# Will this change to a Trainium2 kernel pass its check?

The kernel runs 3 model parts in a row (pythia, phi, minicpm) on the 8 cores of one Trainium2 chip. It is written with Tile and Bass and kept as a source tree under src/, which a build step joins into one file. The check builds it, runs it in the instruction-level simulator with the race detector on, and compares the outputs with a reference. The source before the change passes.

## The change

~~~diff
--- a/src/common/exchange.py
+++ b/src/common/exchange.py
@@ -102,9 +102,9 @@
 def scatter_columns(exchange, name, recv, mine, arrive=True, after=None):
     exchange.broadcast(name, [(recv, mine)], after=after, rearrange="R p S n -> S p R n")
     return exchange.arrive(name, recv) if arrive else None
-def scatter_rows(exchange, name, recv, mine, each, after=None):
+def scatter_rows(exchange, name, recv, mine, each, after=None, arrive=True):
     exchange.broadcast(name, [(recv, mine)], after=after, rearrange="R (S i) f -> S (R i) f", sizes={"i": each})
-    return exchange.arrive(name, recv)
+    return exchange.arrive(name, recv) if arrive else None
 def gather_rows(exchange, name, recv, mine):
     exchange.broadcast(name, [(recv, mine)], repeat="R p f -> S (R p) f")
     return exchange.arrive(name, recv)
--- a/src/minicpm/mix.py
+++ b/src/minicpm/mix.py
@@ -52,8 +52,7 @@
     return [env.whole(name, 0)[:], env.whole(name, 1)[:, 0:P]]
 def run(env, beside, behind_mix, behind_x2):
     apply_w_uv(env)
-    send_mix(env)
-    behind_mix()
+    behind_mix(send_mix(env))
     load_tables(env, "silu")
     beside()
     clear_gate_slots(env)
--- a/src/phi/down.py
+++ b/src/phi/down.py
@@ -2,11 +2,10 @@
 from src.common.base import ALU, AX
 from src.common.evacuate import add, copy
 from src.common.partials import sum_cores
-from src.common.pipeline import copied
 from src.common.vectors import add_to_residual
 from src.common.weave import Woven
 from src.phi.attention import mix_values, transpose_p, turn_mix
-from src.phi.config import BEFORE, BEHIND, CHUNKS, CW, JT, LATE, N_CORES, NL, P, PARTS, REST, RUNS, SHARED, TOKS, TT, TW
+from src.phi.config import BEFORE, BEHIND, CHUNKS, CW, D, JT, LATE, N_CORES, NL, P, PARTS, REST, RUNS, SHARED, TOKS, TW
 from src.phi.exchanges import scatter_head, scatter_tokens, send_rows
 def part_of(c):
     return next((part, c - c0) for part, (c0, c1) in PARTS.items() if c0 <= c < c1)
@@ -34,6 +33,7 @@
     acc = [env.bank("sums0", [P, CW]) for _ in range(CHUNKS)]
     steps = [(j, c) for j in range(JT) for c in range(CHUNKS)]
     mlp = Woven([lambda j=j, c=c: hidden_products(env, acc[c][:], 0, c, j, j + 1, first=0) for j, c in steps]).run
+    prepare_residual(env, 0)
     mlp(8)
     transpose_p(env, 0)
     mlp(3)
@@ -42,23 +42,21 @@
     mix_values(env, 0)
     mlp(2)
     mix_values(env, 1)
-    prepare_residual(env)
-    env.rank(env.dve)
+    prepare_residual(env, 1)
     mlp(5)
     turn_mix(env, 0)
     mlp(4)
     turn_mix(env, 1)
     mlp()
-    partial = env.numbered("partial", 0)
     for c0, c1 in SHARED:
         rest_products(env, 0, [(acc[c][:], c) for c in range(c0, c1)], start=False)
         for c in range(c0, c1):
             mix_products(env, acc[c][:], 0, c, stop=True)
-            copy(env.dve if c % 2 else env.act, chunk(partial, c), acc[c][:])
-    add_residual(env, 0, env.dve)
-    scatter_head(env, partial)
-def chunk(tile, c):
-    return tile[:, c * CW : (c + 1) * CW]
+            take(env, 0, c, acc[c][:])
+    scatter_head(env, env.numbered("partial", 0))
+def take(env, tt, c, acc):
+    out = env.numbered("partial", tt)[:, c * CW : (c + 1) * CW]
+    return add(env.dve, out, acc, out)
 def second_tile(env, c0, c1, banks=None):
     tt, chunks, (part, _) = 1, range(c0, c1), part_of(c0)
     partial, banks = env.numbered("partial", 1), banks or [env.bank("sums1", [P, CW]) for _ in chunks]
@@ -69,13 +67,14 @@
                 rest_products(env, tt, [(bank[:], c) for bank, c in zip(banks, chunks)], start=True)
             mix_products(env, acc, tt, c)
             return hidden_products(env, acc, tt, c, 0, JT, last=JT - 1)
-        return copied(env, fill, acc, chunk(partial, c), [banks[n]])
+        return fill, lambda: [take(env, tt, c, acc)], [banks[n]]
     steps = [step(n) for n in range(len(chunks))]
     read = [env.hid, env.numbered("mixT", tt), *weights(env, part)]
-    env.pipeline.run(steps, len(steps), [env.act], [partial], name=f"phi_down_{c0}", read=read)
-def prepare_residual(env):
-    for tt in range(TT):
-        add_to_residual(env, env.total[tt][:], env.xres[:, tt, :], env.bsum[:])
+    env.pipeline.run(steps, len(steps), [env.dve], [partial], name=f"phi_down_{c0}", read=read)
+def prepare_residual(env, tt):
+    partial = env.numbered("partial", tt)
+    env.pool.memset(partial[:], 0.0)
+    add_to_residual(env, partial[:, bass.ds(env.rank(env.pool) * NL, NL)], env.xres[:, tt, :], env.bsum[:])
 def sum_head(env):
     sum_cores(env.dve, env.head[:], env.recvh[:], None, env.two[:], env.exchange.arrivals_only)
 def fold_matrices(env):
@@ -104,13 +103,11 @@
     second_tile(env, *BEFORE[1])
 def run_behind(env, bank, accs):
     second_tile(env, *BEHIND, [bank])
-    finish_tile(env, 0, accs, env.dve)
+    finish_tile(env, 0, accs, env.act)
 def run_late(env, bank):
     second_tile(env, *LATE, [bank])
-    add_residual(env, 1, env.pool)
-def add_residual(env, tt, engine):
-    own = env.numbered("partial", tt)[:, bass.ds(env.rank(engine) * NL, NL)]
-    add(engine, own, own, env.numbered("total", tt)[:])
-def send_second_tile(env):
-    scatter_tokens(env, 1)
+def send_second_tile(env, mixed):
+    scatter_tokens(env, 1, columns=slice(0, LATE[0] * CW), after=mixed, arrive=False)
+def send_last_chunk(env):
+    scatter_tokens(env, 1, columns=slice(LATE[0] * CW, D))
 
--- a/src/phi/exchanges.py
+++ b/src/phi/exchanges.py
@@ -1,6 +1,6 @@
 from src.common.exchange import scatter_columns, scatter_rows
 from src.common.handover import Rows
-from src.phi.config import FROM, N_CORES, P, RUNS, TOKS, TT
+from src.phi.config import D, FROM, N_CORES, P, RUNS, TOKS, TT
 NAMES = ("head", *(f"{what}{tt}" for what in ("sum", "out") for tt in range(TT)), "next")
 def buffers(env):
     env.rows = [Rows(env, f"rows{tt}", tt * P + first, P - first) for tt, first in enumerate(FROM)]
@@ -8,10 +8,10 @@
 def scatter_head(env, partial):
     mine = partial[0 : env.recvh.shape[0]].rearrange("p (r n) -> p r n", r=N_CORES)
     scatter_columns(env.exchange, "head", env.recvh[:], mine)
-def scatter_tokens(env, tt, after=None):
+def scatter_tokens(env, tt, columns=slice(0, D), after=None, arrive=True):
     rows = TOKS[tt] * N_CORES
-    recv, partial = env.recv[0:rows], env.numbered("partial", tt)[P - rows : P]
-    scatter_rows(env.exchange, f"sum{tt}", recv, partial, TOKS[tt], after=after)
+    recv, partial = env.recv[0:rows, columns], env.numbered("partial", tt)[P - rows : P, columns]
+    scatter_rows(env.exchange, f"sum{tt}", recv, partial, TOKS[tt], after=after, arrive=arrive)
 def send_rows(env, tt):
     rows, mine = env.rows[tt], env.numbered("mine", tt)
     parts = [mine[32 * g : 32 * g + TOKS[tt], :] for g in range(RUNS)]
--- a/src/phi/plan.py
+++ b/src/phi/plan.py
@@ -63,9 +63,7 @@
     hold(DOWN, SUMMED, mixT1=[P, 3, P]),
     hold(DOWN, DOWN, F32, inverse=[P, TT, HL]),
     hold(DOWN, TRAVEL, late=True, partial0=[P, D]),
-    hold(LAST, STORED, late=True, partial1=[P, D]),
-    hold(DOWN, DOWN, F32, total0=[P, NL]),
-    hold(DOWN, SUMMED, F32, late=True, total1=[P, NL]),
+    hold(DOWN, STORED, late=True, partial1=[P, D]),
     hold(LAST, TRAVEL, late=True, head=[HEAD, NL]),
     hold(LAST, LAST, F32, two=[HEAD, 2, NL]),
     hold(TRAVEL, SCORES, late=True, mine0=[P, TW]),
--- a/src/pythia/loads.py
+++ b/src/pythia/loads.py
@@ -6,7 +6,7 @@
     tile = env.numbered("x", i)
     return Load([tile], [(tile[:, a:b], env.ins["x"][i * P : (i + 1) * P, a:b]) for a, b in zip(edges, edges[1:])])
 def first_loads(env):
-    return [x_pieces(env, 0, (0, 1024, D)), x_pieces(env, 1, (0, SPLIT, D))]
+    return [x_pieces(env, 0, (0, 1536, D)), x_pieces(env, 1, (0, SPLIT, D))]
 def angles(env):
     tokens = lambda name: env.ins[name][:, :].rearrange("(i p) e -> p i e", p=P)
     return [Load([], [(env.angles[:, j], tokens(name)) for j, name in enumerate(("cos", "sin"))])]
--- a/src/schedule.py
+++ b/src/schedule.py
@@ -122,15 +122,19 @@
     stream.run("minicpm_gate_up_load4", gate_up([4]) + minicpm_loads.first_down_loads(three))
     minicpm_attention.run_context(three)
     enter("minicpm.mix")
+    def behind_mix(mixed):
+        stream.run("minicpm_mix_down_loads", minicpm_loads.mix_down_loads(three), exchange.mark())
+        phi_down.send_second_tile(two, mixed)
     def behind_x2():
-        phi_down.send_second_tile(two)
-        stream.run("minicpm_last_down_loads", minicpm_loads.last_down_loads(three), exchange.mark())
+        gate = exchange.mark()
+        phi_down.send_last_chunk(two)
+        stream.run("minicpm_last_down_loads", minicpm_loads.last_down_loads(three), gate)
         one.rows[2].store(one, ROW)
         two.rows[0].store(two, ROW)
     minicpm_mix.run(
         three,
         lambda: phi_down.run_late(two, three.ps[phi_plan.LATE_BANK]),
-        lambda: stream.run("minicpm_mix_down_loads", minicpm_loads.mix_down_loads(three), exchange.mark()),
+        behind_mix,
         behind_x2,
     )
     enter("minicpm.ffn")
~~~

## Review

The change splits the second token exchange of phi in two broadcasts, moves the residual into the partial tiles and drops the total tiles. The first question is how src/common/exchange.py counts sends and arrivals, and what mark and after do.

~~~text
$ cat -n src/common/exchange.py | sed -n '1,80p'
1	from contextlib import ExitStack
2	from concourse import bass
3	from src.common.base import ENG, GROUPS, N_CORES
4	from src.common.order import no_wait, wait_for
5	from src.common.routes import seats
6	class Block:
7	    def __init__(self, names, buffers, sent=1, alternate=False):
8	        self.names, self.buffers, self.sent, self.alternate = list(names), list(buffers), sent, alternate
9	class Exchange:
10	    def __init__(self, tc):
11	        self.tc, self.nc, self.stack, self.cc, self.waiting = tc, tc.nc, ExitStack(), None, ()
12	    def open(self, block):
13	        self.close()
14	        names = block.names
15	        self.cc = self.stack.enter_context(self.tc.collective(
16	            replica_groups=GROUPS, shared_outs=block.buffers, sems=len(names) + block.sent,
17	            alternate_barrier_sems=block.alternate,
18	        ))
19	        sems = list(self.cc.sems)
20	        self.sents = sems[len(names) :]
21	        self.slots = dict(zip(names, sems))
22	        self.coming, self.rooted = dict.fromkeys(names, 0), dict.fromkeys(names, 0)
23	        self.triggers, self.waiting = [], set(names)
24	        self.forget_sent()
25	    def close(self):
26	        assert not self.waiting, f"nobody waits for {sorted(self.waiting)}"
27	        self.stack.close()
28	        self.cc = None
29	    def forget_sent(self):
30	        self.sources, self.broadcasts, self.pieces = [], 0, 0
31	    @property
32	    def sent(self):
33	        return self.sents[0] if self.sents else None
34	    def settle(self, seat=None, blocking=False):
35	        assert seat or not self.pieces
36	        count = self.broadcasts * self.nc.gpsimd.remote_dma_broadcast_local_sem_inc
37	        count += self.pieces * seat.engines(seat.rank, 0) if seat and seat.rank else 0
38	        self.cc.wait_inc(self.sent, count, acquire_for_writing=self.sources, block_collective=blocking)
39	    def next_sent(self):
40	        self.sents.pop(0)
41	        self.forget_sent()
42	    def broadcast(self, name, parts, sizes=None, after=None, **word):
43	        for dst, mine in parts:
44	            self.coming[name] += self.cc.remote_dma_broadcast_einops(
45	                dst, mine, remote_sem=self.slots[name], local_sem=self.sent, sizes=sizes, **word
46	            )
47	            if after is not None:
48	                wait_for(self.tc, self.cc.last_trigger.ins, after, "goes first")
49	            self.triggers.append(self.cc.last_trigger)
50	            self.sources.append(mine)
51	            self.broadcasts += 1
52	    def mark(self):
53	        return self.nc.gpsimd.nop()
54	    def send(self, name, seat, target, pairs):
55	        to, mask = seat.chip[target], seat.mask(seat.rank, target)
56	        for dst, mine in pairs:
57	            self.cc.remote_dma(
58	                dst, mine, remote_sem=self.slots[name], local_sem=self.sent, pid=to.pnc, routing_id=to.rid,
59	                dma_engine_mask=mask,
60	            )
61	    def settle_last(self):
62	        for seat in seats(self.tc, ENG.Pool):
63	            self.settle(seat, blocking=True)
64	    def to_root(self, routes):
65	        for name, pieces, _ in routes:
66	            self.rooted[name] += len(pieces(0))
67	            self.pieces += len(pieces(0))
68	            self.sources += [mine for _, mine in pieces(0)]
69	            self.waiting.remove(name)
70	        for seat in seats(self.tc, ENG.Pool):
71	            for name, pieces, buffer in routes:
72	                if seat.rank:
73	                    self.send(name, seat, 0, pieces(seat.rank))
74	                else:
75	                    engines = sum(seat.engines(r, 0) for r in range(1, N_CORES))
76	                    self.cc.wait_inc(self.slots[name], self.rooted[name] * engines, acquire=[buffer])
77	    def to_root_fused(self, name, pieces, buffer, inc):
78	        self.waiting.remove(name)
79	        for seat in seats(self.tc, ENG.Pool):
80	            if seat.rank == 0:
~~~

Lines 42 to 51 add each broadcast to coming[name] and count it in self.broadcasts, which forget_sent resets. Lines 52 and 53 make a mark a gpsimd nop. How does arrive compute its wait?

~~~text
$ cat -n src/common/exchange.py | sed -n '77,125p'
77	    def to_root_fused(self, name, pieces, buffer, inc):
78	        self.waiting.remove(name)
79	        for seat in seats(self.tc, ENG.Pool):
80	            if seat.rank == 0:
81	                self.cc.wait_inc(self.slots[name], inc, acquire=[buffer])
82	                continue
83	            to = seat.chip[0]
84	            there = lambda dst: bass.Dst(dst, rid=to.rid, pnc=to.pnc, write_sem=self.slots[name].sem)
85	            self.cc.remote_dma_fused([
86	                bass.RemoteDMATransfer(dma_engine_mask=mask, srcs=[bass.Src(mine)], dsts=[there(dst)])
87	                for dst, mine, mask in pieces(seat.rank)
88	            ])
89	    def swap(self, name, pieces, buffer):
90	        self.waiting.remove(name)
91	        for seat in seats(self.tc, ENG.Pool):
92	            mate = seat.rank ^ 1
93	            self.send(name, seat, mate, pieces(seat.rank))
94	            self.cc.wait_inc(self.slots[name], seat.engines(mate, seat.rank), acquire=[buffer])
95	    def arrive(self, name, *buffers):
96	        self.waiting.remove(name)
97	        return self.cc.wait_inc(self.slots[name], self.coming.pop(name), acquire=list(buffers))
98	    def arrivals_only(self, reader):
99	        return no_wait(self.tc, reader, self.triggers, "the arrivals cover the data")
100	    def store(self, queue, rank, out, src, row=None):
101	        queue.dma_start(out=out, in_=src, cond=rank == 0, max_dma_last_dim=row)
102	def scatter_columns(exchange, name, recv, mine, arrive=True, after=None):
103	    exchange.broadcast(name, [(recv, mine)], after=after, rearrange="R p S n -> S p R n")
104	    return exchange.arrive(name, recv) if arrive else None
105	def scatter_rows(exchange, name, recv, mine, each, after=None):
106	    exchange.broadcast(name, [(recv, mine)], after=after, rearrange="R (S i) f -> S (R i) f", sizes={"i": each})
107	    return exchange.arrive(name, recv)
108	def gather_rows(exchange, name, recv, mine):
109	    exchange.broadcast(name, [(recv, mine)], repeat="R p f -> S (R p) f")
110	    return exchange.arrive(name, recv)
111	def gather_columns(exchange, name, recv, mine, runs):
112	    by_core = recv.rearrange("p (c r f) -> p c r f", c=runs, r=N_CORES)
113	    exchange.broadcast(name, [(by_core, mine)], repeat="R p c f -> S p c R f")
114	    return exchange.arrive(name, recv)
~~~

The order of phases decides the life of partial0 and partial1. What does src/schedule.py run around minicpm.mix, and where are the second tile and its exchange handled?

~~~text
$ cat -n src/schedule.py | sed -n '60,139p'
60	    pythia_down.section(one, 1, two.x, beside)
61	    beside.end()
62	    pythia_down.last_tile(one)
63	    enter("pythia.turn")
64	    stream.run("phi_second_loads", phi_loads.bias_loads(two) + phi_loads.v_loads(two, range(KS - 1)))
65	    pythia_down.last_tile_turn(one)
66	    enter("pythia.last")
67	    stream.run("phi_third_loads", phi_loads.v_loads(two, [KS - 1]) + phi_loads.down_loads(two, range(DOWNS[0])))
68	    pythia_down.last_tile_rest(one, lambda: phi_up.ahead(two))
69	def run_phi(program, one, two, three):
70	    enter, exchange, stream = program.arena.enter, program.exchange, program.stream
71	    enter("phi.up")
72	    beside = Beside({12: pythia_down.tail(one, two.x)})
73	    phi_up.run(two, beside)
74	    enter("phi.mid")
75	    phi_up.run_mid(two, beside)
76	    enter("phi.norm")
77	    stream.run("phi_out_loads", phi_loads.out_loads(two))
78	    phi_up.run_norm(two)
79	    enter("phi.qk")
80	    exchange.settle_last()
81	    buffers = phi_exchanges.buffers(two) + minicpm_exchanges.buffers(three)
82	    exchange.open(Block(phi_exchanges.NAMES + minicpm_exchanges.NAMES, buffers, sent=0))
83	    stream.run("minicpm_first_loads", minicpm_loads.first_loads(three))
84	    phi_qkv.run_qk(two)
85	    enter("phi.v")
86	    stream.run("minicpm_early_loads", minicpm_loads.early_loads(three))
87	    phi_qkv.run_v(two)
88	    enter("phi.down")
89	    stream.run("minicpm_cache_loads", minicpm_loads.cache_loads(three))
90	    one.rows[3].store(one, ROW)
91	    stream.run("minicpm_w_uv", minicpm_loads.w_uv(three))
92	    minicpm_queries.first_constants(three)
93	    phi_down.first_tile(two)
94	    enter("phi.last")
95	    stream.run("minicpm_w_o0", minicpm_loads.w_o(three, 0), exchange.mark())
96	    minicpm_queries.ahead(three)
97	    phi_down.run_before(two, lambda rows: hand_to_minicpm(two, three, rows))
98	def hand_to_minicpm(two, three, rows):
99	    arrived = hand_over(two, "next", three.x[:], rows.unsqueeze(1), own=(two.pool, three.xs[:].unsqueeze(1)))
100	    three.stream.run("minicpm_w_o1", minicpm_loads.w_o(three, 1), two.exchange.mark())
101	    two.exchange.store(two.sp, two.rank(two.sp), two.out[0 : three.x.shape[0], :], three.x[:], row=ROW)
102	    return arrived
103	def store_last(two, after):
104	    two.stream.wait(after)
105	    two.rows[1].store(two)
106	def run_minicpm(program, one, two, three):
107	    enter, exchange, stream = program.arena.enter, program.exchange, program.stream
108	    enter("minicpm.queries")
109	    three.by_hand()
110	    gate_up = minicpm_loads.gate_up(three)
111	    stream.run("minicpm_gate_up_load0", gate_up([0]))
112	    scratch = two.recvh[:].rearrange("p r n -> p (r n)")
113	    travelling = minicpm_queries.run(three, scratch, lambda: phi_down.fold_matrices(two))
114	    enter("minicpm.travel")
115	    stream.run("minicpm_gate_up_load1", gate_up([1, 2]), travelling)
116	    phi_down.run_behind(two, three.ps[phi_plan.BEHIND_BANK], minicpm_mix.two_banks(three, "first_rows"))
117	    minicpm_keys.early_latents(three, 0)
118	    enter("minicpm.scores")
119	    stream.run("minicpm_gate_up_load3", gate_up([3]))
120	    minicpm_attention.run_scores(three)
121	    enter("minicpm.context")
122	    stream.run("minicpm_gate_up_load4", gate_up([4]) + minicpm_loads.first_down_loads(three))
123	    minicpm_attention.run_context(three)
124	    enter("minicpm.mix")
125	    def behind_x2():
126	        phi_down.send_second_tile(two)
127	        stream.run("minicpm_last_down_loads", minicpm_loads.last_down_loads(three), exchange.mark())
128	        one.rows[2].store(one, ROW)
129	        two.rows[0].store(two, ROW)
130	    minicpm_mix.run(
131	        three,
132	        lambda: phi_down.run_late(two, three.ps[phi_plan.LATE_BANK]),
133	        lambda: stream.run("minicpm_mix_down_loads", minicpm_loads.mix_down_loads(three), exchange.mark()),
134	        behind_x2,
135	    )
136	    enter("minicpm.ffn")
137	    last_rows = lambda: phi_down.finish_tile(two, 1, minicpm_mix.two_banks(three, "last_rows"), two.act)
138	    minicpm_ffn.run(three, last_rows, lambda left: store_last(two, left))
~~~

exchange.arrive (line 97) waits for the sum of all broadcasts under a name. The first of the two sends in minicpm.mix now falls before run_late, the second after it. Hazards to settle: the wait of sum1; partial1 placed from phi.down; pipeline engines now DVE; the bf16 residual. What do the lines after sum_head in src/phi/down.py read?

~~~text
$ cat -n src/phi/down.py | sed -n '79,117p'
79	def sum_head(env):
80	    sum_cores(env.dve, env.head[:], env.recvh[:], None, env.two[:], env.exchange.arrivals_only)
81	def fold_matrices(env):
82	    for tt, tok in enumerate(TOKS):
83	        select, rows = env.numbered("select", tt), tok * N_CORES
84	        env.dve.memset(select[:], 0.0)
85	        with env.nc.allow_low_precision("sums of one-hot rows are exact"):
86	            same = env.ident[0:rows, 0:rows].rearrange("p (r t) -> p t r", t=tok)
87	            env.dve.tensor_reduce(out=select[0:rows, 0:tok], in_=same, axis=AX.X, op=ALU.add)
88	def finish_tile(env, tt, accs, engine):
89	    rows, mine, at = TOKS[tt] * N_CORES, env.numbered("mine", tt), 0
90	    recv, select = env.recv[0:rows], env.numbered("select", tt)[0:rows]
91	    for acc in accs:
92	        end = at + acc.shape[1]
93	        for g in range(RUNS):
94	            part = recv[:, g * TW + at : g * TW + end]
95	            env.exchange.arrivals_only(env.mm(acc[32 * g : 32 * g + 32, :], select, part, start=True))
96	        copy(engine, mine[:, at:end], acc)
97	        at = end
98	    send_rows(env, tt)
99	def run_before(env, hand_over):
100	    second_tile(env, *BEFORE[0])
101	    sum_head(env)
102	    arrived = hand_over(env.head[:])
103	    scatter_tokens(env, 0, after=arrived)
104	    second_tile(env, *BEFORE[1])
105	def run_behind(env, bank, accs):
106	    second_tile(env, *BEHIND, [bank])
107	    finish_tile(env, 0, accs, env.dve)
108	def run_late(env, bank):
109	    second_tile(env, *LATE, [bank])
110	    add_residual(env, 1, env.pool)
111	def add_residual(env, tt, engine):
112	    own = env.numbered("partial", tt)[:, bass.ds(env.rank(engine) * NL, NL)]
113	    add(engine, own, own, env.numbered("total", tt)[:])
114	def send_second_tile(env):
115	    scatter_tokens(env, 1)
~~~

Lines 88 to 98 of src/phi/down.py read recv under arrivals_only. The split of the columns is set by LATE[0] times CW. What are LATE, BEHIND, BEFORE, CW, D, TOKS and NL?

~~~text
$ cat -n src/phi/config.py | sed -n '1,60p'
1	from src.common.base import ALL_CORES, N_CORES, P
2	T = 256
3	TT = T // P
4	D = 2560
5	KC = 4
6	KD = D // P
7	KS = KD // KC
8	DC = P * KC
9	DOWNS = (4, 6, 10)
10	UP_CUTS = (*((k, k + 1) for k in range(4)), *((k, k + 2) for k in range(4, KD, 2)))
11	FIRST_CUTS = 5
12	MID_CUT, NORM_CUT = 7, 9
13	HEADS = 32
14	HL = HEADS // N_CORES
15	E = 80
16	ROT = 16
17	NL = HL * E
18	FL = 10240 // N_CORES
19	JT = FL // P
20	CHUNKS = 5
21	CW = D // CHUNKS
22	PARTS = {"a": (0, 3), "b": (3, 4), "c": (4, 5)}
23	REST = NL - 2 * P
24	ROWS = ("b_q", "b_k", "b_v", "b_o", "b_down")
25	SCALE = 0.111803399
26	EPS = 1e-5
27	MASKED = -1e30
28	SHARED = ((0, 2), (2, 4), (4, 5))
29	BEFORE = (0, 2), (2, 3)
30	BEHIND, LATE = (3, 4), (4, 5)
31	HEAD = 32
32	FROM = (HEAD, 0)
33	TOKS = tuple((P - first) // N_CORES for first in FROM)
34	RUNS = 4
35	TW = D // RUNS
36	def input_shard_spec():
37	    by_column, by_entry = (None, ALL_CORES), (ALL_CORES,)
38	    return {
39	        "w_q": by_column, "b_q": by_entry,
40	        "w_k": by_column, "b_k": by_entry,
41	        "w_v": by_column, "b_v": by_entry,
42	        "w_o": (ALL_CORES, None), "b_o": by_entry,
43	        "w_up": by_column, "b_up": by_entry,
44	        "w_down": (ALL_CORES, None), "b_down": by_entry,
45	    }
~~~

The split is at column 4 x 512 = 2048 of D = 2560, and NL is 320. What does src/common/pipeline.py order by itself, with env.dve and take in place of env.act and copied?

~~~text
$ cat -n src/common/pipeline.py | sed -n '1,80p'
1	from src.common.evacuate import copy
2	def copied(env, fill, acc, out, tiles):
3	    return fill, lambda: [copy(env.act, out, acc)], tiles
4	class Pipeline:
5	    def __init__(self, tc):
6	        self.tc = tc
7	        self.full, self.free = tc.alloc_semaphore("pipeline_full"), tc.alloc_semaphore("pipeline_free")
8	    def alone(self, fill, finished, name):
9	        done = {}
10	        with self.tc.tile_critical(name=name, done=done):
11	            fill().then_inc(self.full, 1)
12	            done[(self.full, 1)] = finished
13	    def run(self, steps, banks, engines, finished, name, read=()):
14	        pe, counts, done = self.tc.nc.tensor, [], {}
15	        assert len(engines) == 1 or banks >= len(steps) and not any(tiles for _, _, tiles in steps), name
16	        with self.tc.tile_critical(name=name, done=done):
17	            for n, (fill, drain, tiles) in enumerate(steps):
18	                if n >= banks:
19	                    pe.wait_ge(self.free, counts[n - banks])
20	                fill().then_inc(self.full, 1)
21	                for engine in engines:
22	                    engine.wait_ge(self.full, n + 1)
23	                drained = drain()
24	                for inst in drained:
25	                    inst.then_inc(self.free, 1)
26	                counts.append((counts[-1] if counts else 0) + len(drained))
27	                done[(self.free, counts[-1])] = list(tiles)
28	            done[(self.free, counts[-1])] += finished
29	            done[(self.full, len(steps))] = list(read)
~~~

Pipeline.run puts fill and drain into one tile_critical, with waits by full and free; the partial tile is in finished. Where in lib/concourse is wait_inc of the collective?

~~~text
$ grep -rnE 'def (tile_critical|wait_inc|remote_dma_broadcast_einops|collective|_collective|last_trigger)|block_collective' lib/concourse
(library or docs, not printed)
~~~

The grep points to lib/concourse/tile.py lines 607 to 806 for wait_inc. The question is what it orders when Pool executes nothing and two broadcasts carry one semaphore.

~~~text
$ cat -n lib/concourse/tile.py | sed -n '676,755p'
(library or docs, not printed)
~~~

Lines 739 to 743 of tile.py make readers wait by the acquired buffer. With the change the one arrive of sum1 acquires recv[0:rows, 2048:2560], while finish_tile reads columns from 0 on. Do docs say whether dependencies go by tile or by the bytes of an AP?

~~~text
$ grep -rnE 'overlap|granular|disjoint|whole tile|per tile|byte range|acquire=' docs
(library or docs, not printed)
~~~

The grep pointed to docs/trainium-docs/programming-models/02-tile.md, lines 48 and 147 to 157. How are a section's entry waits formed?

~~~text
$ cat -n docs/trainium-docs/programming-models/02-tile.md | sed -n '120,172p'
(library or docs, not printed)
~~~

The finish of tile 1 is placed in minicpm.ffn by src/schedule.py lines 137 and 138. Where in src does minicpm run last_rows?

~~~text
$ grep -rnE 'last_rows|first_rows|finish_tile|arrive=|\.arrive\(|add_no_dep|declare_no_dep|data_deps' src
src/pythia/sums.py:26:    scatter_columns(env.exchange, f"sum{i}", here, mine, arrive=False, after=env.handed.get(i - RECEIVERS))
src/pythia/sums.py:28:        env.exchange.arrive(f"sum{i}", env.groups[i][:])
src/schedule.py:116:    phi_down.run_behind(two, three.ps[phi_plan.BEHIND_BANK], minicpm_mix.two_banks(three, "first_rows"))
src/schedule.py:137:    last_rows = lambda: phi_down.finish_tile(two, 1, minicpm_mix.two_banks(three, "last_rows"), two.act)
src/schedule.py:138:    minicpm_ffn.run(three, last_rows, lambda left: store_last(two, left))
src/common/order.py:7:        tc.declare_no_dep(inst.ins, other.ins, reason=reason)
src/common/exchange.py:102:def scatter_columns(exchange, name, recv, mine, arrive=True, after=None):
src/common/exchange.py:104:    return exchange.arrive(name, recv) if arrive else None
src/common/exchange.py:107:    return exchange.arrive(name, recv)
src/common/exchange.py:110:    return exchange.arrive(name, recv)
src/common/exchange.py:114:    return exchange.arrive(name, recv)
src/phi/down.py:88:def finish_tile(env, tt, accs, engine):
src/phi/down.py:107:    finish_tile(env, 0, accs, env.dve)
src/minicpm/plan.py:75:    banks(TRAVEL, TRAVEL, first_rows=(7, 4)),
src/minicpm/plan.py:76:    banks(FFN, FFN, last_rows=(2, 7)),
src/minicpm/ffn.py:80:def run(env, last_rows, stores):
src/minicpm/ffn.py:88:    last_rows()
~~~

In src/pythia/sums.py line 28 the arrive names a whole group, here only a slice. What does src/minicpm/ffn.py wait for on PE ahead of last_rows?

~~~text
$ cat -n src/minicpm/ffn.py | sed -n '60,105p'
60	    def tile_(hid, w, parts, first_core=0, start=False):
61	        w = w.rearrange("p (s n) -> p s n", n=NL)
62	        for bank, s, n in parts:
63	            s -= first_core
64	            for g in range(4):
65	                out = bank[32 * g : 32 * g + 32, 0 : n * NB]
66	                env.mm(out, hid, w[:, s : s + n, NB * g : NB * g + NB], start=start)
67	    tile_(env.hidr[:], env.wdr[:], parts, start=True)
68	    for t in range(KT_F - 1):
69	        w, at = env.cut("wd", WD_CHUNKS, t)
70	        tile_(env.hidt[:, t, :], w[:, at, :], parts)
71	    last = env.hidt[:, KT_F - 1, :]
72	    tile_(last, env.wdl[0][:], parts[:1])
73	    tile_(last, env.wdl[1][:], parts[1:], first_core=4)
74	    for engine, (bank, s, n) in zip((env.dve, env.act, env.dve), parts):
75	        copy(engine, env.psend[:, s : s + n].rearrange("p s n -> p (s n)"), bank[:, 0 : n * NB])
76	def sum_shares(env):
77	    out = env.whole("out")[:, 0:NB]
78	    add_up(env, out, [env.precv[:, r, :] for r in range(CORES)])
79	    copy(env.dve, env.fin[:], out)
80	def run(env, last_rows, stores):
81	    square_x2(env)
82	    apply_g_m(env)
83	    sum_of_squares(env)
84	    gate_up(env, (*range(0, 10, 2), *range(1, 10, 2)))
85	    rms_of_x2(env)
86	    gate_up(env, (*range(10, KT_D, 2), *range(11, KT_D, 2)))
87	    gated_activation(env)
88	    last_rows()
89	    warm_bank(env, *WARM["ACTIVATION"])
90	    hid_transposes(env)
91	    warm_bank(env, *WARM["THIN2"])
92	    down(env)
93	    send_partial(env)
94	    stores(warm_bank(env, *WARM["SHARES_LEAVE"]))
95	    warm_bank(env, *WARM["SHARES"])
96	    sum_shares(env)
97	    send_out(env)
98	    store(env)
~~~

src/minicpm/ffn.py line 88 runs last_rows behind the gate products. The memory layout stays open.

## Verdict

1. The change sends partial1[:, 0:2048] behind the mix arrival and columns 2048 to 2560 behind x2, both under sum1 (LATE[0] x CW = 4 x 512).
2. Before, scatter_rows called arrive with recv over all columns. Now the first send passes arrive=False, and the arrive of the second passes its own recv, env.recv[0:rows, 2048:2560]. The count is right, since broadcast adds both to coming (line 44), but the acquired buffer is a slice.
3. finish_tile(1) reads recv[:, g * 640 + at : ...] on PE. For g = 0, columns 0 to 512 lie outside the acquired slice. By tile.py lines 739 to 743, what this core later reads from or writes to a buffer named in acquire= is held for the arrivals, as is a write of this core to an SBUF write block that those buffers share; a read of other columns is in neither group. arrivals_only removes the edge to the triggers. ffn.py lines 80 to 88 show no wait on sum1. Those matmuls likely read while peers' writes are unordered. This weighs most. pythia/sums.py line 28 acquires the whole group instead.
4. Overwriting recv while a peer reads rows of tile 0: the send waits for mixed, which likely follows the peers' finish_tile(0); PE order there stays open.
5. In this section with done=, Tile makes each DVE add wait for work ahead of the section on the tensors it touches (02-tile.md line 153); the residual precedes them. The bf16 rounding is likely small.
6. Open: whether partial1 from phi.down fits (5120 more bytes, 2 x 1280 fewer), whether slot waits on pool close a cycle, and the changed pythia load cut.

Forecast: data race.

## The check

~~~text
tile_stack_pythia_phi_minicpm.py: 50 modules, 2892 lines
E   concourse.bass_interp.WorkerRaceCondition: Worker process crashed during simulation: 1 (exit code 1), 2 (exit code 1), 3 (exit code 1), 4 (exit code 1), 5 (exit code 1), 6 (exit code 1), 7 (exit code 1), 8 (exit code 1)
E   Worker 1 raised bass_rust.RaceCondition: Multi-core race on phi_recv_6648: prior op issued by core 5, current op issued by core 0 (detected on core 0)
E   READ(phi_recv_6648) without proper synchronization with prior op WRITE(phi_recv_6648) that updates collective_3_88 to 18, but this READ only waited on collective_3_88 >= 16.
E   Prior Instruction I-8503 :  PL RemoteDMABroadcastHostgenTriggerAnt wait:S[DMAHOSTGEN1_88]>=64 out=[dt.bfloat16@phi_recv_6648_set:[[2560, 128], [1, 2048]]] in=[dt.bfloat16@phi_partial1_7008_set:[[2560, 128], [1, 2048]]] contiguous_bytes=4096 remote_sem=116 remote_sem_name=collective_3_88 local_sem_update=SyncUpdate(sync_type='semaphore', id=147, ant_name='DMAHOSTGEN2_88', update_mode='sem-add-imm', update_value=16, update_reg=None) src_stride_d=4194304 src_stride_i=262144 src_stride_j=0 dst_stride_s=4194304 dst_stride_i=262144 dst_stride_j=0 dim_i=16 dim_j=1 dst_shared=False cce=0 cce_dtype=0 replica_group_size=8 port_peer_only=False  layer=timed_kernel
E   Current Instruction I-8747 :  PE Matmult out=[dt.float32@minicpm_bank2_7204_set:[[512, 32], [1, 512]]] in=[dt.bfloat16@phi_recv_6648_set:[[2560, 128], [1, 512]], dt.bfloat16@phi_select1_7352_set:[[32, 128], [1, 32]]] start_tensor_calc=True stop_tensor_calc=True tile_size=(128, 32) tile_position=(0, 0) ldweights=False  layer=timed_kernel
E   Prior WRITE AP: PhysicalAccessPattern(ap=[[2560, 16], [1, 2048]], offset=204800, dtype=dt.bfloat16, dynamic_ap_info=None, memref='phi_recv_6648', memsetref='phi_recv_6648_set', shape_register=None, bass_ap=None)
E   Current READ AP: PhysicalAccessPattern(ap=[[2560, 128], [1, 512]], offset=0, dtype=dt.bfloat16, dynamic_ap_info=None, memref='phi_recv_6648', memsetref='phi_recv_6648_set', shape_register=None, bass_ap=None)
E   Shadow view of prior WRITE:3639
E   Shadow view of current READ:3954
E   Prior Instruction Traceback:
E     File "test_sim_stack_pythia_phi_minicpm.py", line 1161, in test_tile_stack_pythia_phi_minicpm
E       _rtest()
E     File "test_sim_stack_pythia_phi_minicpm.py", line 867, in test_tile_stack_pythia_phi_minicpm
E       _ret = tile_stack_pythia_phi_minicpm_kernel(tc, ins, outs)
E     File "src/main.py:9, in tile_stack_pythia_phi_minicpm_kernel
E       schedule__run(tc, ins, outs)
E     File "src/schedule.py:38, in schedule__run
E       schedule__run_minicpm(program, one, two, three)
E     File "src/schedule.py:134, in schedule__run_minicpm
E       minicpm_mix__run(
E     File "src/minicpm/mix.py:55, in minicpm_mix__run
E       behind_mix(minicpm_exchanges__send_mix(env))
E     File "src/schedule.py:127, in behind_mix
E       phi_down__send_second_tile(two, mixed)
E     File "src/phi/down.py:110, in phi_down__send_second_tile
E       phi_exchanges__scatter_tokens(env, 1, columns=slice(0, phi_config__LATE[0] * phi_config__CW), after=mixed, arrive=False)
E     File "src/phi/exchanges.py:14, in phi_exchanges__scatter_tokens
E       common_exchange__scatter_rows(env.exchange, f"sum{tt}", recv, partial, phi_config__TOKS[tt], after=after, arrive=arrive)
E     File "src/common/exchange.py:106, in common_exchange__scatter_rows
E       exchange.broadcast(name, [(recv, mine)], after=after, rearrange="R (S i) f -> S (R i) f", sizes={"i": each})
E     File "src/common/exchange.py:44, in broadcast
E       self.coming[name] += self.cc.remote_dma_broadcast_einops(
E     File "concourse/tile.py", line 989, in remote_dma_broadcast_einops
E     File "concourse/bass.py", line 830, in remote_dma_broadcast_einops
E   Current Instruction Traceback:
E     File "test_sim_stack_pythia_phi_minicpm.py", line 1161, in test_tile_stack_pythia_phi_minicpm
E       _rtest()
E     File "test_sim_stack_pythia_phi_minicpm.py", line 867, in test_tile_stack_pythia_phi_minicpm
...
E     File "src/common/program.py:54, in mm
E       return self.pe.matmul(out, lhsT=lhsT, rhs=rhs, start=start, stop=True, skip_group_check=True)
E   caused by RuntimeError: in instruction I-8747: OpDebugInfo(OpDebugInfoData { op_name: None, tensorizer_id: None, filename: Some("tile_stack_pythia_phi_minicpm.py"), lineno: Some(712), bass_funcname: Some("common_program__Layer.mm"), kernel_name: Some("test_tile_stack_pythia_phi_minicpm:timed_kernel"), 
E   (The other workers' errors are in this exception's `raised`, and on stderr.)
1 failed
~~~

## Finding the cause

The run gave a RaceCondition on phi_recv, between the early broadcast and a matmul that reads columns 0 to 512, whose wait on the slot was for 16 while the write brings it to 18. The question now is whether an arrive that names all columns of recv brings the check to a pass.

The message names I-8503, the broadcast from src/phi/down.py line 110 into phi_recv columns 0 to 2048, and I-8747, a PE matmul that reads 128 rows, columns 0 to 512, of phi_recv. The write updates collective_3_88 to 18, and the reader had waited for 16. In src/phi/exchanges.py, scatter_tokens now slices recv by columns and hands that slice to scatter_rows, which arrives with it. The early send has arrive=False, so the one arrive of sum1 acquires columns 2048 to 2560, though its count covers both broadcasts. The matmul of finish_tile for g = 0 touches none of these columns, and arrivals_only drops its edge to the triggers. The columns argument of scatter_tokens in the change set it off.

~~~diff
--- a/src/phi/exchanges.py
+++ b/src/phi/exchanges.py
@@ -11,7 +11,9 @@
 def scatter_tokens(env, tt, columns=slice(0, D), after=None, arrive=True):
     rows = TOKS[tt] * N_CORES
     recv, partial = env.recv[0:rows, columns], env.numbered("partial", tt)[P - rows : P, columns]
-    scatter_rows(env.exchange, f"sum{tt}", recv, partial, TOKS[tt], after=after, arrive=arrive)
+    scatter_rows(env.exchange, f"sum{tt}", recv, partial, TOKS[tt], after=after, arrive=False)
+    if arrive:
+        env.exchange.arrive(f"sum{tt}", env.recv[0:rows])
 def send_rows(env, tt):
     rows, mine = env.rows[tt], env.numbered("mine", tt)
     parts = [mine[32 * g : 32 * g + TOKS[tt], :] for g in range(RUNS)]
~~~

The check likely passes. The build and the layout already went through. Every matmul of finish_tile(1) now reads acquired columns and so waits for the sum of both broadcasts. A further fault, such as another race behind this one or wrong values, is possible but less likely.

~~~text
tile_stack_pythia_phi_minicpm.py: 50 modules, 2894 lines
Relative error of output 0 in the simulator: 4.098e-03
Relative error of output 1 in the simulator: 6.195e-03
Relative error of output 2 in the simulator: 7.914e-03
1 passed
~~~

## Why

The change splits sum1 into two broadcasts into recv: columns 0 to 2048 with arrive=False, then columns 2048 to 2560. In src/phi/exchanges.py, scatter_tokens slices recv, and scatter_rows hands that slice to arrive, so the one arrive of sum1 counts both broadcasts but acquires the last 512 columns. The first run stopped with a RaceCondition: a PE matmul read columns 0 to 512 of phi_recv after waiting for collective_3_88 >= 16, while the early broadcast's write brings it to 18. The patch changed just the acquired buffer, to env.recv[0:rows], with both broadcasts kept, and the check passed.

In these runs, the kernel raced when the arrive of sum1 acquired fewer columns of recv than finish_tile reads, and passed when it acquired all of them, as the source before the change does.

Read before the verdict: src/common/exchange.py:1-80, src/common/exchange.py:77-125, src/schedule.py:60-139, src/phi/down.py:79-117, src/phi/config.py:1-60, src/common/pipeline.py:1-80, lib/concourse/tile.py:676-755, docs/trainium-docs/programming-models/02-tile.md:120-172, src/minicpm/ffn.py:60-105.
